# Will this change to a Trainium2 kernel pass its check?

The kernel runs 3 model parts in a row (pythia1b, helium, granmoe) on the 8 cores of one Trainium2 chip. It is written with Tile and Bass and kept as a source tree under src/, which a build step joins into one file. The check builds it, runs it in the instruction-level simulator with the race detector on, and compares the outputs with a reference. The source before the change passes.

## The change

~~~diff
--- a/src/granmoe/keys.py
+++ b/src/granmoe/keys.py
@@ -16,7 +16,9 @@
     return there
 def pad(k, s):
     t = k.gr.keys[2]
-    s.frees(k.pool.up(k.nc.gpsimd.memset(t[64:128], 0.0)), t)
+    there = k.pool.up(k.nc.gpsimd.memset(t[64:128], 0.0))
+    s.frees(there, t)
+    return there
 def pairs(k, s, which):
     return [pair(k, s, i) for i in which]
 
--- a/src/helium/gate.py
+++ b/src/helium/gate.py
@@ -11,14 +11,14 @@
 def products(k, s, gains, between):
     nc, p = k.nc, k.he
     banks = k.banks.hold(s, len(FF))
-    wait(nc.tensor, *(bank.free for bank in banks))
     for i in range(K - LAST):
         if i in between:
             between[i](k.pe.up(inst))
         wait(nc.tensor, gains[i], k.mark.get(("weights", i)))
         for f, bank in enumerate(banks):
+            if i == 0:
+                wait(nc.tensor, bank.free)
             inst = step(k, f, bank.f, i)
-    between[K - LAST](k.pe.up(inst))
     wait(nc.tensor, *gains[K - LAST:], k.mark["weights", K - LAST])
     marks = []
     for f, bank in enumerate(banks):
@@ -28,7 +28,7 @@
     s.frees(marks[-1], *p.w_gate, *p.w_up, *p.h)
     k.banks.release(banks)
     return list(zip(banks, marks))
-def finish(k, s, f, bank, done, root):
+def scale(k, f, bank, done, root):
     nc, p, n = k.nc, k.he, FF[f]
     g, u = p.g[f % 2], p.u[f % 2]
     wait(nc.vector, done, root, k.mark.get(("g", f % 2)))
@@ -36,9 +36,20 @@
     wait(nc.scalar, m)
     b = k.act.up(nc.scalar.activation(out=g[0:n], in_=g[0:n], func=ACT.Silu))
     bank.free = k.dve.up(nc.vector.tensor_tensor(out=u[0:n], in0=bank.f[0:n, ROWS:2 * ROWS], in1=p.root[0:n], op=ALU.mult))
-    wait(nc.vector, b, bank.free)
+    return b, bank.free
+def multiply(k, s, f, *marks):
+    nc, p, n = k.nc, k.he, FF[f]
+    g, u = p.g[f % 2], p.u[f % 2]
+    wait(nc.vector, *marks)
     there = k.dve.up(nc.vector.tensor_tensor(out=p.hid[f][0:n], in0=g[0:n], in1=u[0:n], op=ALU.mult))
     k.mark["g", f % 2] = there
     s.frees(there, p.hid[f], g, u, p.root)
-    s.frees(b, g)
+def finish(k, s, made, root):
+    before = None
+    for f, (bank, done) in enumerate(made):
+        marks = scale(k, f, bank, done, root)
+        if before:
+            multiply(k, s, *before)
+        before = (f, *marks)
+    multiply(k, s, *before)
 
--- a/src/schedule.py
+++ b/src/schedule.py
@@ -68,7 +68,7 @@
         up.tiles(k, s, LATE, (6, 7))
         s.frees(k.mark["scores"], p.q, p.k)
     with Section(k) as s:
-        k.stream.run(s, granmoe_load.cache(k, "v") + granmoe_load.projections(k))
+        k.stream.run(s, granmoe_load.cache(k, "v"))
         tables.residual(k, s)
         rotation.spread(k, s)
     rotation.emit(k)
@@ -93,37 +93,37 @@
     nc, p = k.nc, k.py
     with Section(k) as s:
         last = [(f, *up.product(k, s, EARLY, f)) for f in (5, 6, 7)]
-        up.finish(k, s, EARLY, *last[0])
+        for one in last:
+            up.finish(k, s, EARLY, *one)
         gains = helium_norm.gains(k, s, 0)
-        for one in last[1:]:
-            up.finish(k, s, EARLY, *one)
+        odd_weights(k, s, gains[0], last[-1][-1])
         gains += helium_norm.gains(k, s, 1)
         nc.scalar.preload_act_table(ACT.Sqrt)
         wait(nc.scalar, last[-1][-1])
         total = helium_norm.squares(k, s)
         roots = []
         made = gate.products(k, s, gains, {
-            3: lambda mark: odd_weights(k, s, mark),
-            9: lambda _: rows.turn(k, s, p.own[LATE], (0, 1), p.rows[LATE], p.rows[LATE][:, :, 0]),
-            12: lambda _: roots.append(helium_norm.root(k, s, total)),
+            6: lambda _: rows.turn(k, s, p.own[LATE], (0, 1), p.rows[LATE], p.rows[LATE][:, :, 0]),
+            10: lambda _: roots.append(helium_norm.root(k, s, total)),
         })
-        for f, (bank, done) in enumerate(made):
-            gate.finish(k, s, f, bank, done, roots[0])
+        gate.finish(k, s, made, roots[0])
     rows.send(k, p.late_rows, p.rows[LATE])
     with Section(k) as s:
-        keys.pad(k, s)
         down.tiles(k, s, EARLY, EVEN[:4])
         helium_down.tiles(k, s, range(8))
     k.x.scatter_parts(k.he.recv[0][:], k.he.part[0][:])
     with Section(k) as s:
         helium_down.tiles(k, s, range(8, 16))
         output.zeros(k, s)
-def odd_weights(k, s, mark):
-    wait(k.nc.sync, mark)
+def odd_weights(k, s, here, up_done):
+    wait(k.nc.sync, here)
     marks = k.stream.run(s, helium_load.gate_up(k, 1))
     for half in range(2):
         k.mark["weights", 8 + 4 * half] = marks[2 * half:2 * half + 2]
-    k.stream.run(s, helium_load.down(k) + granmoe_load.output(k) + granmoe_load.cache(k, "k"))
+    k.stream.run(s, helium_load.down(k) + granmoe_load.output(k))
+    wait(k.nc.gpsimd, up_done)
+    wait(k.nc.sync, keys.pad(k, s))
+    k.stream.run(s, granmoe_load.cache(k, "k") + granmoe_load.projections(k))
 def granmoe(k):
     p, he = k.py, k.he
     with Section(k) as s:
~~~

## Review

The diff moves the projections load and the pad into odd_weights, which already loaded the key cache, and returns a mark from keys.pad. This look, taken from the hunks of src/schedule.py, asks in what order the sections, tiles and loads around lines 60 to 129 run before the change.

~~~text
$ cat -n src/schedule.py | sed -n '50,129p'
50	        project.emit(k, s, vectors, more)
51	def attention_and_late_rows(k):
52	    p = k.py
53	    with Section(k) as s:
54	        k.stream.run(s, helium_load.gate_up(k, 0))
55	        rest = scores.emit(k, s)
56	        up.tiles(k, s, LATE, (0,))
57	        project.turn_values(k, s)
58	        for one in rest:
59	            scores.divide(k, s, *one)
60	        up.tiles(k, s, LATE, (1, 2))
61	        mix.turn(k, s, LATE)
62	        up.tiles(k, s, LATE, (3,))
63	        mix.values(k, s, LATE)
64	        up.tiles(k, s, LATE, (4,))
65	        mix.turn(k, s, EARLY)
66	        up.tiles(k, s, LATE, (5,))
67	        mix.values(k, s, EARLY)
68	        up.tiles(k, s, LATE, (6, 7))
69	        s.frees(k.mark["scores"], p.q, p.k)
70	    with Section(k) as s:
71	        k.stream.run(s, granmoe_load.cache(k, "v") + granmoe_load.projections(k))
72	        tables.residual(k, s)
73	        rotation.spread(k, s)
74	    rotation.emit(k)
75	    with Section(k) as s:
76	        down.tiles(k, s, LATE, EVEN)
77	    k.x.scatter_parts(p.recv[LATE][0][:], p.part[LATE][0][:])
78	    with Section(k) as s:
79	        down.tiles(k, s, LATE, ODD)
80	    k.x.scatter_parts(p.recv[LATE][1][:], p.part[LATE][1][:])
81	def late_exchange(k):
82	    p = k.py
83	    with Section(k) as s:
84	        up.tiles(k, s, EARLY, (0,))
85	        wait(k.nc.vector, k.mark["hid", EARLY, 0])
86	        fold.tile_on_dve(k, s, LATE, 0)
87	        up.tiles(k, s, EARLY, (1, 2, 3))
88	        fold.tile_on_dve(k, s, LATE, 1)
89	        up.tiles(k, s, EARLY, (4,))
90	    for j in range(2):
91	        k.x.gather_tiles(p.y[j][:], p.own[LATE][j][:])
92	def helium(k):
93	    nc, p = k.nc, k.py
94	    with Section(k) as s:
95	        last = [(f, *up.product(k, s, EARLY, f)) for f in (5, 6, 7)]
96	        up.finish(k, s, EARLY, *last[0])
97	        gains = helium_norm.gains(k, s, 0)
98	        for one in last[1:]:
99	            up.finish(k, s, EARLY, *one)
100	        gains += helium_norm.gains(k, s, 1)
101	        nc.scalar.preload_act_table(ACT.Sqrt)
102	        wait(nc.scalar, last[-1][-1])
103	        total = helium_norm.squares(k, s)
104	        roots = []
105	        made = gate.products(k, s, gains, {
106	            3: lambda mark: odd_weights(k, s, mark),
107	            9: lambda _: rows.turn(k, s, p.own[LATE], (0, 1), p.rows[LATE], p.rows[LATE][:, :, 0]),
108	            12: lambda _: roots.append(helium_norm.root(k, s, total)),
109	        })
110	        for f, (bank, done) in enumerate(made):
111	            gate.finish(k, s, f, bank, done, roots[0])
112	    rows.send(k, p.late_rows, p.rows[LATE])
113	    with Section(k) as s:
114	        keys.pad(k, s)
115	        down.tiles(k, s, EARLY, EVEN[:4])
116	        helium_down.tiles(k, s, range(8))
117	    k.x.scatter_parts(k.he.recv[0][:], k.he.part[0][:])
118	    with Section(k) as s:
119	        helium_down.tiles(k, s, range(8, 16))
120	        output.zeros(k, s)
121	def odd_weights(k, s, mark):
122	    wait(k.nc.sync, mark)
123	    marks = k.stream.run(s, helium_load.gate_up(k, 1))
124	    for half in range(2):
125	        k.mark["weights", 8 + 4 * half] = marks[2 * half:2 * half + 2]
126	    k.stream.run(s, helium_load.down(k) + granmoe_load.output(k) + granmoe_load.cache(k, "k"))
127	def granmoe(k):
128	    p, he = k.py, k.he
129	    with Section(k) as s:
~~~

Those lines show the old order: odd_weights loads down, output and the key cache inside the helium section, and the pad and projections run elsewhere. This look, from gr.keys and the loader names in the diff, asks where keys, projections and related tiles are allocated, loaded and read.

~~~text
$ grep -rnE 'gr\.(keys|w_|proj)|keys\b|def (cache|projections|gate_up|down|output|pad|run|frees|gains|squares|at|reuse)\b|w_gate|w_up' src
src/main.py:9:        "pythia1b_w_up": cols, "pythia1b_b_up": (SPLIT,), "pythia1b_w_down": rows,
src/main.py:10:        "helium_w_gate": cols, "helium_w_up": cols, "helium_w_down": rows,
src/schedule.py:6:from src.granmoe import keys, load as granmoe_load, mix as granmoe_mix, norm as granmoe_norm, output, project as granmoe_project
src/schedule.py:16:def run(tc, ins, outs):
src/schedule.py:114:        keys.pad(k, s)
src/schedule.py:155:        turned = keys.pairs(k, s, range(12))
src/common/stream.py:22:    def run(self, s, loads):
src/common/order.py:37:    def frees(self, mark, *tensors):
src/pythia1b/project.py:54:    keys = products(k, s, "w_k", (0, 1), ready)
src/pythia1b/project.py:66:    k0, k1 = (finish(k, s, j, *keys[j], p.k[:, j, :], k.col("pythia1b_b_k", j), 1.0, spread) for j in range(2))
src/pythia1b/project.py:83:    s.frees(keys[1][1], p.w_k)
src/pythia1b/plan.py:14:        self.w_up = [a("mlp", 8192 * (1 + i), f"w_up{i}", [P, 4, 1024], BF, (0, 6)) for i in range(4)]
src/pythia1b/up.py:11:    pairs = [(p.w_up[c // 4][:, c % 4, f * P:(f + 1) * P], p.hm[:, c, first:first + n]) for c in range(K)]
src/pythia1b/up.py:13:    s.frees(done, p.hm, *p.w_up)
src/pythia1b/scores.py:6:    keys = 192 if i < 2 else 384
src/pythia1b/scores.py:8:    out = bank.f[0:Q, 0:keys]
src/pythia1b/scores.py:11:        nc.tensor.matmul(out, lhsT=p.q[:, m, i * Q:(i + 1) * Q], rhs=p.k[:, m, 0:keys], start=m == 0, stop=False, skip_group_check=True)
src/pythia1b/scores.py:12:    done = k.pe.up(nc.tensor.matmul(bank.f[0:Q, i * Q:keys], lhsT=k.use(k.ident)[0:Q, 0:Q], rhs=k.mask[:, 0:keys - i * Q], start=False, stop=True, skip_group_check=True))
src/pythia1b/scores.py:13:    return bank, done, out, p.p[i][:, 0:keys], p.soft[:, i, :]
src/pythia1b/load.py:21:def projections(k):
src/pythia1b/load.py:29:    loads = [(t, t[:], quads(w("w_up")[512 * i:512 * i + 512, :])) for i, t in enumerate(p.w_up)]
src/granmoe/plan.py:14:        self.keys = [a("hm", 3072 * j, f"g_keys{j}", [P, 24, 64], BF, (8, 9)) for j in range(3)]
src/granmoe/load.py:8:def projections(k):
src/granmoe/load.py:13:def cache(k, which):
src/granmoe/load.py:14:    tensors = k.gr.keys if which == "k" else k.gr.v
src/granmoe/load.py:17:def output(k):
src/granmoe/load.py:18:    return [(k.gr.w_o, k.gr.w_o[:], k.ins["granmoe_w_o"][:, :])]
src/granmoe/keys.py:10:        src = p.keys[j][:, 2 * i:2 * i + 2, :].rearrange("p b e -> p (b e)")
src/granmoe/keys.py:14:    s.frees(done, *p.keys)
src/granmoe/keys.py:17:def pad(k, s):
src/granmoe/keys.py:18:    t = k.gr.keys[2]
src/build.py:68:        self.imports = list(dict.fromkeys([m for m, _, _ in self.names.values()] + list(self.modules.values())))
src/helium/norm.py:5:def gains(k, s, j):
src/helium/norm.py:10:def squares(k, s):
src/helium/gate.py:8:    for h, w in enumerate((p.w_gate, p.w_up)):
src/helium/gate.py:28:    s.frees(marks[-1], *p.w_gate, *p.w_up, *p.h)
src/helium/plan.py:6:        self.w_gate = [a("early", 28160 * j, f"w_gate{j}", [P, 8, UNITS], BF, (3, 8)) for j in range(2)]
src/helium/plan.py:7:        self.w_up = [a("early", 28160 * j + 14080, f"h_w_up{j}", [P, 8, UNITS], BF, (3, 8)) for j in range(2)]
src/helium/load.py:4:def gate_up(k, j):
src/helium/load.py:5:    both = ((k.he.w_gate[j], "helium_w_gate"), (k.he.w_up[j], "helium_w_up"))
(41 lines in all)
~~~

That grep placed g_keys in region hm from src/granmoe/plan.py line 14 with range (8, 9), and pythia's w_up in region mlp with range (0, 6). This look asks which bytes and ranges the granmoe projection weights, keys and output weights take.

~~~text
$ cat -n src/granmoe/plan.py | sed -n '1,45p'
1	from src.common.names import BF, F32, P
2	from src.granmoe.config import K, KEYS, PAIRS, ROWS
3	class Plan:
4	    def __init__(self, k):
5	        a = k.arena.place
6	        self.w_q = a("tail", 0, "g_w_q", [P, K, P], BF, (0, 10))
7	        self.w_kv = a("tail", 2048, "g_w_kv", [P, K, P], BF, (0, 10))
8	        self.rot = a("tail", 4096, "g_rot", [P, 3, P], BF, (0, 10))
9	        self.sel = a("small", 384, "g_sel", [P, 2, P], BF, (0, 6))
10	        self.swp = a("small", 896, "g_swp", [P, 2, P], BF, (0, 6))
11	        self.angles = a("tail", 4864, "g_angles", [P, 64], BF, (5, 6))
12	        self.angle_row = a("tail", 4992, "g_angle_row", [1, 64], BF, (0, 6))
13	        self.w_o = a("mlp", 36864, "g_w_o", [P, 1024], BF, (8, 10))
14	        self.keys = [a("hm", 3072 * j, f"g_keys{j}", [P, 24, 64], BF, (8, 9)) for j in range(3)]
15	        self.v = [a("att", 5376 + 3072 * j, f"g_v{j}", [P, 24, 64], BF, (5, 10)) for j in range(3)]
16	        self.kt = a("early", 0, "g_kt", [P, PAIRS, KEYS], BF, (9, 10))
17	        self.y1 = a("small", 0, "g_y1", [P, K, ROWS], BF, (0, 11))
18	        self.sq = a("early", 14720, "g_sq", [P, K, ROWS], BF, (10, 10))
19	        self.h = a("early", 15104, "g_h", [P, K, ROWS], BF, (10, 10))
20	        self.root = a("early", 15488, "g_root", [P, ROWS], F32, (10, 10))
21	        self.qkv = a("early", 15584, "g_qkv", [P, 2, ROWS], BF, (10, 10))
22	        self.qb = a("early", 15680, "g_qb", [P, PAIRS * 52], BF, (10, 10))
23	        self.vn = a("early", 16928, "g_vn", [ROWS, 64], BF, (10, 10))
24	        self.p = a("early", 17056, "g_p", [48, KEYS], BF, (10, 10))
25	        self.pt = a("early", 17728, "g_pt", [P, 3, 48], BF, (10, 10))
26	        self.mix = a("early", 18016, "g_mix", [P, ROWS], BF, (10, 10))
27	        self.y2 = a("early", 18112, "g_y2", [P, K, ROWS], BF, (11, 11))
28	        self.rows = a("early", 18496, "g_rows", [ROWS, 1024], BF, (11, 11))
29	        self.soft = a("early", 20544, "g_soft", [48, 4], F32, (10, 10))
30	        self.recv = a("small", 3072, "g_recv", [P, 8, 192], BF, (0, 11))
~~~

The same grep placed pythia's w_up at offsets of 8192 times (1 + i) in region mlp and left its neighbours unprinted. This look asks which other tiles of src/pythia1b/plan.py lie in regions hm and mlp, and with what ranges.

~~~text
$ cat -n src/pythia1b/plan.py | sed -n '1,50p'
1	from src.common.names import BF, F32, P
2	from src.pythia1b.config import FF_TILES, HALF, K, Q, ROWS
3	class Plan:
4	    def __init__(self, k):
5	        a = k.arena.place
6	        self.w_k = a("early", 0, "w_k", [P, K, 256], BF, (0, 2))
7	        self.w_q = a("early", 8192, "w_q", [P, K, 256], BF, (0, 2))
8	        self.w_v = a("early", 16384, "w_v", [P, K, 256], BF, (0, 2))
9	        self.x = [a("early", 24576 + 4096 * i, f"x{i}", [P, 2048], BF, (0, 1)) for i in range(3)]
10	        self.xt = a("early", 36864, "xt", [P, K, ROWS], BF, (1, 2))
11	        self.ha = a("early", 49152, "ha", [P, K, ROWS + 2], BF, (1, 2))
12	        self.hm = a("hm", 0, "hm", [P, K, ROWS + 2], BF, (1, 6))
13	        self.w_o = a("mlp", 0, "w_o", [P, 2, 2048], BF, (0, 10))
14	        self.w_up = [a("mlp", 8192 * (1 + i), f"w_up{i}", [P, 4, 1024], BF, (0, 6)) for i in range(4)]
15	        self.w_down = [a("mlp", 8192 * (5 + i), f"w_down{i}", [P, 2, 2048], BF, (0, 10)) for i in range(4)]
16	        self.stats = a("att", 14208, "stats", [P, 2, 4, 6], F32, (1, 2))
17	        self.sums = a("att", 14400, "sums", [P, 2], F32, (1, 2))
18	        self.junk = a("att", 5376, "junk", [P, 2048], BF, (1, 1))
19	        self.mv = a("att", 14496, "mv", [P, 2, 3], F32, (1, 2))
20	        self.var = a("att", 14528, "var", [P, 2, 2], F32, (1, 2))
21	        self.split = a("att", 14560, "split", [P, 2, 2, 3], BF, (1, 2))
22	        self.mean = a("part", 6144, "mean_bc", [P, ROWS], F32, (2, 8))
23	        self.root = a("part", 7680, "root_bc", [P, ROWS], F32, (2, 8))
24	        self.tmp = [a("part", 9216 + 1536 * i, f"tmp{i}", [P, ROWS], F32, (2, 2)) for i in range(2)]
25	        self.pre = [a("part", 9216 + 768 * i, f"pre{i}", [P, HALF], F32, (3, 8)) for i in range(4)]
26	        self.folded = a("const", 1632, "folded", [P, 14, 2], F32, (2, 6))
27	        self.up_bias = a("const", 1760, "up_bias", [P, FF_TILES, 2], F32, (2, 6))
28	        self.soft = a("const", 1536, "soft", [Q, 4, 4], F32, (3, 4))
29	        self.bias = a("const", 1600, "bias_od", [P, 2], F32, (0, 11))
30	        self.xc = a("att", 2304, "xc", [P, 3, 256], BF, (1, 6))
31	        self.angle_rows = a("att", 1536, "angle_rows", [Q, 2, P], BF, (0, 1))
32	        self.angles = a("part", 2048, "angles", [Q, 4, 4, 32], BF, (0, 2))
33	        self.xct = a("att", 0, "xct", [P, 2, ROWS], BF, (0, 11))
34	        self.cos = a("att", 3840, "cos", [64, ROWS], BF, (0, 2))
35	        self.sin = a("att", 4608, "sin", [64, ROWS], BF, (0, 2))
36	        self.k = a("att", 5376, "k", [P, 2, ROWS], BF, (2, 4))
37	        self.q = a("att", 6912, "q", [P, 2, ROWS], BF, (2, 4))
38	        self.v = a("att", 8448, "v", [P, 3, 256], BF, (2, 4))
39	        self.vt = a("part", 0, "vt", [P, 2, ROWS], BF, (2, 4))
40	        self.turn = a("att", 9984, "turn", [64, 2, ROWS], F32, (2, 2))
41	        self.p = [a("att", 9984 + 768 * i, f"p{i}", [Q, ROWS], BF, (3, 4)) for i in range(4)]
42	        self.pt = [a("att", 3840, "pt_early", [P, 2, HALF], BF, (4, 4)), a("att", 13056, "pt_late", [P, 3, HALF], BF, (4, 4))]
43	        self.mix = [a("att", 1536, "mix_early", [P, 2, HALF], BF, (4, 10)), a("att", 4608, "mix_late", [P, 2, HALF], BF, (4, 5))]
44	        self.hid = [[a("hid", 3072 * (1 - h) + 384 * f, f"hid{h}{f}", [P, HALF], BF, (4, 5) if h else (6, 10)) for f in range(FF_TILES)] for h in range(2)]
45	        self.part = [[a("part", 3072 * j, f"part{h}{j}", [P, 8, HALF], BF, (5, 6) if h else (9, 11)) for j in range(2)] for h in range(2)]
46	        self.recv = [None, [a("late", 3072 * j, f"recv1{j}", [P, 8, HALF], BF, (0, 6)) for j in range(2)]]
47	        self.recv[0] = [a(*at, f"recv0{j}", [P, 8, HALF], BF, life) for j, (at, life) in enumerate(((("att", 2304), (7, 11)), (("mlp", 24576), (10, 11))))]
48	        self.y = [a("late", 6144 + 3072 * j, f"y{j}", [P, 8, HALF], BF, (0, 10)) for j in range(2)]
49	        self.own = [[a("small", 6144 + 768 * (1 - h) + 384 * j, f"own{h}{j}", [P, HALF], BF, (5, 11)) for j in range(2)] for h in range(2)]
50	        self.seen = a("const", 1824, "seen", [1, 16], BF, (0, 1))
~~~

The plans put g_keys at bytes 0 to 9216 of hm, where pythia's hm also lives until phase 6, g_w_q and g_w_kv in tail and helium's gate and up weights in early. This look asks which tensors projections and cache load.

~~~text
$ cat -n src/granmoe/load.py | sed -n '1,30p'
1	from src.common.names import P
2	from src.granmoe.config import TILES
3	def tiles(ap):
4	    return ap.rearrange("(k p) n -> p k n", p=P)
5	def angles(k):
6	    t = k.gr.angle_row
7	    return [(t, t[:, 32 * i:32 * i + 32], k.ins[name][0:1, :]) for i, name in enumerate(("granmoe_cos", "granmoe_sin"))]
8	def projections(k):
9	    p = k.gr
10	    return [(p.w_q, p.w_q[:], tiles(k.ins["granmoe_w_q"][:, :])),
11	            (p.w_kv, p.w_kv[:, :, 0:64], tiles(k.ins["granmoe_w_k"][:, :])),
12	            (p.w_kv, p.w_kv[:, :, 64:128], tiles(k.ins["granmoe_w_v"][:, :]))]
13	def cache(k, which):
14	    tensors = k.gr.keys if which == "k" else k.gr.v
15	    src = k.ins[f"granmoe_{which}_past"]
16	    return [(tensors[j], tensors[j][0:n], src[:, 0, P * j:P * j + n, :].rearrange("b p e -> p b e")) for j, n in TILES]
17	def output(k):
18	    return [(k.gr.w_o, k.gr.w_o[:], k.ins["granmoe_w_o"][:, :])]
~~~

The earlier grep put k.stream.run at src/common/stream.py line 22, and the diff now waits on nc.sync between two of its runs. This look asks which engines start the loads, what semaphore counts them, and what each load waits for.

~~~text
$ cat -n src/common/stream.py | sed -n '1,60p'
1	from src.common.order import Count, wait
2	LANES = 8
3	class Stream:
4	    def __init__(self, k):
5	        self.nc = k.nc
6	        self.lanes = [Count(k.tc, f"lane{i}") for i in range(LANES)]
7	        self.last = [None] * LANES
8	        self.turn = 0
9	    def load(self, s, tensor, dst, src, queue=None):
10	        i = self.turn % LANES
11	        self.turn += 1
12	        queue = queue or self.nc.sync
13	        wait(queue, self.last[i])
14	        self.last[i] = self.lanes[i].up(queue.dma_start(out=dst, in_=src), by=16)
15	        s.frees(self.last[i], tensor)
16	        return self.last[i]
17	    def batch(self, s, count, loads, queue):
18	        for _, dst, src in loads:
19	            mark = count.up(queue.dma_start(out=dst, in_=src), by=16)
20	        s.frees(mark, *(tensor for tensor, _, _ in loads))
21	        return mark
22	    def run(self, s, loads):
23	        return [self.load(s, tensor, dst, src) for tensor, dst, src in loads]
~~~

The earlier grep put s.frees at src/common/order.py line 37; the diff passes it the pad's mark and drops the frees of g on the Silu mark in src/helium/gate.py. This look asks how Section, frees and wait turn marks into waits.

~~~text
$ cat -n src/common/order.py | sed -n '1,75p'
1	class Count:
2	    def __init__(self, tc, name):
3	        self.name, self.sem = name, tc.alloc_semaphore(name)
4	        self.n = 0
5	        self.entry = 0
6	        self.seen = {}
7	    def up(self, inst, after=None, by=1):
8	        if after is not None and after[1] > after[0].entry:
9	            inst.wait_op(after[0].sem, after[1] - after[0].entry, "sem-ge")
10	        inst.then_inc(self.sem, by)
11	        self.n += by
12	        return self, self.n
13	def flat(marks):
14	    for mark in marks:
15	        if isinstance(mark, list):
16	            yield from flat(mark)
17	        elif mark is not None:
18	            yield mark
19	def wait(engine, *marks):
20	    for mark in flat(marks):
21	        count, value = mark
22	        if value > count.entry and value > count.seen.get(engine, 0):
23	            engine.wait_ge(count.sem, value - count.entry)
24	            count.seen[engine] = value
25	class Section:
26	    def __init__(self, k):
27	        self.k, self.done, self.last, self.constants = k, {}, {}, {}
28	    def __enter__(self):
29	        for count in self.k.counts:
30	            count.entry = count.n
31	            count.seen = {}
32	        self.guard = self.k.tc.tile_critical(done=self.done)
33	        self.guard.__enter__()
34	        self.banks = {}
35	        self.k.section = self
36	        return self
37	    def frees(self, mark, *tensors):
38	        count, value = mark
39	        assert value > count.entry, "a mark from before this section"
40	        for t in tensors:
41	            before = self.last.get((t.name, count.name))
42	            self.last[t.name, count.name] = (count, max(value, before[1] if before else 0), t)
43	    def __exit__(self, *exc):
44	        if exc[0] is None:
45	            for bank in self.banks.values():
46	                for mark in flat([bank.free]):
47	                    if mark[1] > mark[0].entry:
48	                        self.frees(mark, bank.tensor)
49	            for count, value, t in self.last.values():
50	                self.done.setdefault((count.sem, value - count.entry), []).append(t[:])
51	            for count in self.k.counts:
52	                if count.n > count.entry:
53	                    self.done.setdefault((count.sem, count.n - count.entry), [])
54	            if self.done:
55	                self.done[next(iter(self.done))].extend(t[:] for t in self.constants.values())
56	            self.k.section = None
57	        return self.guard.__exit__(*exc)
~~~

The plan of pythia1b gives hm the range (1, 6), and the earlier grep showed up.py putting p.hm into its operand pairs at line 11 and passing it to s.frees at line 13; the diff waits on last[-1][-1] from up.product. This look asks what up.product returns last.

~~~text
$ cat -n src/pythia1b/up.py | sed -n '1,45p'
1	from src.common import matmul
2	from src.common.names import ACT, ALU, P
3	from src.common.order import wait
4	from src.pythia1b import norm
5	from src.pythia1b.config import HALF, K, LATE, columns
6	def product(k, s, half, f):
7	    p = k.py
8	    bank = k.banks.next(s)
9	    first = columns(half).start
10	    n = HALF + 2 if half == LATE else HALF
11	    pairs = [(p.w_up[c // 4][:, c % 4, f * P:(f + 1) * P], p.hm[:, c, first:first + n]) for c in range(K)]
12	    done = matmul.group(k, bank, bank.f[:, 0:n], pairs)
13	    s.frees(done, p.hm, *p.w_up)
14	    return bank, done
15	def finish(k, s, half, f, bank, done):
16	    nc, p = k.nc, k.py
17	    pre, kept, m = p.pre[f % 4], p.folded[:, 6 + f, :], None
18	    if half == LATE:
19	        wait(nc.vector, done)
20	        m = k.dve.up(nc.vector.tensor_tensor(out=kept, in0=bank.f[:, HALF:HALF + 2], in1=p.up_bias[:, f, :], op=ALU.add))
21	        s.frees(m, p.up_bias)
22	    m = norm.centre(k, bank, done, HALF, columns(half), pre, kept[:, 0:1], m, k.mark.get(("pre", f % 4)))
23	    wait(nc.scalar, m)
24	    there = k.act.up(nc.scalar.activation(out=p.hid[half][f][:], in_=pre[:], func=ACT.Gelu_apprx_tanh, bias=kept[:, 1:2], scale=1.0))
25	    k.mark["hid", half, f] = k.mark["pre", f % 4] = there
26	    s.frees(there, p.hid[half][f], pre, p.folded)
27	    s.frees(m, p.mean, p.root, p.folded)
28	def tiles(k, s, half, which):
29	    for f in which:
30	        finish(k, s, half, f, *product(k, s, half, f))
~~~

up.product returns the tensor-engine mark of f, which closes pad over hm if gpsimd waits for it. However g_w_o at mlp 36864 to 38912 lies inside w_up3 at 32768 to 40960, and its load comes before that wait. This look, from gains[0] in the diff, asks which engine produces gains[0] and what it waits for.

~~~text
$ cat -n src/helium/norm.py | sed -n '1,40p'
1	from src.common import rms, setup
2	from src.common.names import ACT, ALU
3	from src.common.order import wait
4	from src.helium.config import EPS, K, ROWS
5	def gains(k, s, j):
6	    nc, p = k.nc, k.he
7	    marks = [k.dve.up(nc.vector.tensor_scalar_mul(p.h[j][:, r, :], k.py.y[j][:, r, :], k.col("helium_g_m", 2 * r + j))) for r in range(8)]
8	    s.frees(marks[-1], k.py.y[j])
9	    return marks
10	def squares(k, s):
11	    nc, p = k.nc, k.he
12	    read, total = [None, None], None
13	    for c in range(4):
14	        j, r = divmod(4 * c, 8)
15	        sq, acc = p.sq[c % 2], p.acc[min(c, 1)]
16	        wait(nc.scalar, read[c % 2])
17	        there = k.act.up(nc.scalar.activation(out=sq[:], in_=k.py.y[j][:, r:r + 4, :], func=ACT.Square))
18	        s.frees(there, k.py.y[j])
19	        wait(nc.vector, there, total)
20	        read[c % 2] = total = k.dve.up(nc.vector.tensor_tensor(out=acc[:], in0=sq[:, 0:2, :], in1=sq[:, 2:4, :], op=ALU.add))
21	        if c:
22	            total = k.dve.up(nc.vector.tensor_tensor(out=p.acc[0][:], in0=p.acc[0][:], in1=acc[:], op=ALU.add), after=total)
23	    total = k.dve.up(nc.vector.tensor_tensor(out=p.sums[:], in0=p.acc[0][:, 0, :], in1=p.acc[0][:, 1, :], op=ALU.add), after=total)
24	    s.frees(total, *p.sq, *p.acc)
25	    return total
26	def root(k, s, total):
27	    p = k.he
28	    bank = k.banks.next(s)
29	    done = rms.add_squares(k, bank.f[:, 0:ROWS], [p.sums[:]], True, True, bank.free, total)
30	    s.frees(done, p.sums)
31	    there = rms.inverse_root(k, bank, done, bank.f[:, 0:ROWS], p.root[:], 128 * K, setup.eps_column(k, EPS), ACT.Silu)
32	    s.frees(there, p.root)
33	    return there
~~~

src/granmoe/load.py showed that projections writes w_q and w_kv, both in region tail, and helium's gate and up weights lie in early. This look asks which helium tiles lie in tail, mlp, hm or early and how the odd half and the down weights overlap other live tiles.

~~~text
$ cat -n src/helium/plan.py | sed -n '1,35p'
1	from src.common.names import BF, F32, P
2	from src.helium.config import FF, ROWS, UNITS
3	class Plan:
4	    def __init__(self, k):
5	        a = k.arena.place
6	        self.w_gate = [a("early", 28160 * j, f"w_gate{j}", [P, 8, UNITS], BF, (3, 8)) for j in range(2)]
7	        self.w_up = [a("early", 28160 * j + 14080, f"h_w_up{j}", [P, 8, UNITS], BF, (3, 8)) for j in range(2)]
8	        self.w_down = [a("mlp", 8192 * (1 + i), f"h_w_down{i}", [P, 2, 2048], BF, (8, 9)) for i in range(3)]
9	        self.w_down.append(a("mlp", 32768, "h_w_down3", [P, 1, 2048], BF, (8, 9)))
10	        self.g = [a("early", 56320 + 768 * i, f"g{i}", [P, ROWS], F32, (8, 8)) for i in range(2)]
11	        self.u = [a("early", 57856 + 768 * i, f"u{i}", [P, ROWS], F32, (8, 8)) for i in range(2)]
12	        self.root = a("early", 59392, "root", [P, ROWS], F32, (8, 8))
13	        self.sq = [a("hm", 9216 + 1536 * i, f"sq{i}", [P, 4, ROWS], BF, (8, 8)) for i in range(2)]
14	        self.acc = [a("small", at, f"h_acc{i}", [P, 2, ROWS], F32, (8, 8)) for i, at in enumerate((9472, 1408))]
15	        self.sums = a("small", 11008, "h_sums", [P, ROWS], BF, (8, 8))
16	        self.seen = a("small", 9472, "h_seen", [1, 16], BF, (10, 10))
17	        self.h = [a("part", 3072 * j, f"h{j}", [P, 8, ROWS], BF, (8, 8)) for j in range(2)]
18	        self.hid = [a("hid", 384 * f, f"h_hid{f}", [P, ROWS], BF, (8, 9)) for f in range(len(FF))]
19	        self.part = [a("part", 6144 + 3072 * j, f"h_part{j}", [P, 8, ROWS], BF, (9, 10)) for j in range(2)]
20	        self.recv = [a("late", 3072 * j, f"h_recv{j}", [P, 8, ROWS], BF, (9, 11)) for j in range(2)]
21	        self.own = [a("small", 7680 + 384 * j, f"h_own{j}", [P, ROWS], BF, (10, 11)) for j in range(2)]
22	        self.rows = a("mlp", 8192, "h_rows", [96, 2, 2, 8, P], BF, (10, 11))
~~~

gains runs on nc.vector; h_w_down at mlp 8192 to 36864 also lies over pythia's w_up, and no helium tile lies in tail. This look, from the projections load the diff moves, asks who reads w_q and w_kv, what n is for key tile 2, who else lies in tail and hm, and which counts a Section resets.

~~~text
$ grep -rnE 'w_kv|w_q\b|TILES = |KEYS = |LAST = |"hm"|"tail"|counts|gpsimd|rotation|def centre' src
src/main.py:6:        "pythia1b_w_q": cols, "pythia1b_w_k": cols, "pythia1b_w_v": cols, "pythia1b_w_o": rows,
src/main.py:11:        "granmoe_w_q": cols, "granmoe_w_k": cols, "granmoe_w_v": cols, "granmoe_w_o": rows,
src/schedule.py:7:from src.granmoe import rotation, scores as granmoe_scores
src/schedule.py:40:        wait(k.nc.gpsimd, k.mark["x", 2])
src/schedule.py:41:        s.frees(k.pool.up(k.nc.gpsimd.memset(k.py.seen[:], 0.0)), k.py.seen)
src/schedule.py:45:        for name, marks in zip(("w_k", "w_q", "w_v"), (k.stream.run(s, w) for w in load.projections(k))):
src/schedule.py:73:        rotation.spread(k, s)
src/schedule.py:74:    rotation.emit(k)
src/common/arena.py:9:    "hm": 12352,
src/common/arena.py:13:    "tail": 5120,
src/common/order.py:29:        for count in self.k.counts:
src/common/order.py:51:            for count in self.k.counts:
src/common/constants.py:3:    nc.gpsimd.memset(t, 1.0)
src/common/constants.py:5:    nc.gpsimd.affine_select(out=t, in_=t, pattern=[[-1, n]], compare_op=ALU.is_equal, fill=0.0, base=0, channel_multiplier=1)
src/common/constants.py:7:    nc.gpsimd.memset(t, 0.0)
src/common/constants.py:8:    nc.gpsimd.affine_select(out=t, in_=t, pattern=[[-1, 2 * rows]], compare_op=ALU.is_ge, fill=-(2.0**100), base=0, channel_multiplier=1)
src/common/constants.py:10:    nc.gpsimd.memset(t, 0.0)
src/common/constants.py:12:    nc.gpsimd.affine_select(out=t, in_=t, pattern=[[-1, n]], compare_op=ALU.not_equal, fill=-1.0, base=-half, channel_multiplier=1)
src/common/constants.py:13:    nc.gpsimd.affine_select(out=t, in_=t, pattern=[[-1, n]], compare_op=ALU.not_equal, fill=1.0, base=half, channel_multiplier=1)
src/common/kernel.py:14:        self.counts = [self.pe, self.act, self.dve, self.pool, *self.small, *self.stream.lanes]
src/pythia1b/norm.py:72:def centre(k, bank, done, n, rows, tmp, weight, *marks):
src/pythia1b/config.py:6:HEAD_TILES, FF_TILES = 2, 8
src/pythia1b/project.py:17:    w = {"w_k": p.w_k, "w_q": p.w_q, "w_v": p.w_v}[name]
src/pythia1b/project.py:61:    (q0,) = products(k, s, "w_q", (0,))
src/pythia1b/project.py:63:    (q1,) = products(k, s, "w_q", (1,))
src/pythia1b/project.py:84:    s.frees(q1[1], p.w_q)
src/pythia1b/plan.py:7:        self.w_q = a("early", 8192, "w_q", [P, K, 256], BF, (0, 2))
src/pythia1b/plan.py:12:        self.hm = a("hm", 0, "hm", [P, K, ROWS + 2], BF, (1, 6))
src/pythia1b/load.py:12:    p, pool = k.py, k.nc.gpsimd
src/pythia1b/load.py:24:            for t, n in ((p.w_k, "w_k"), (p.w_q, "w_q"), (p.w_v, "w_v"))]
src/pythia1b/rotary.py:11:    wait(nc.gpsimd, there, angles, k.mark.get("turned"))
src/pythia1b/rotary.py:12:    own = k.pool.up(nc.gpsimd.tensor_tensor(out=p.turn[:, 0, :], in0=t[0:TURNED, 0, :], in1=p.cos[:], op=ALU.mult))
src/pythia1b/rotary.py:15:    wait(nc.gpsimd, own, bank.free)
src/pythia1b/rotary.py:16:    k.mark["turned"] = k.pool.up(nc.gpsimd.tensor_tensor(out=t[0:TURNED, 0, :], in0=p.turn[:, 0, :], in1=p.turn[:, 1, :], op=ALU.add))
src/granmoe/mix.py:5:TILES = [(0, 128), (1, 128), (2, 65)]
src/granmoe/config.py:3:KEYS = 321
src/granmoe/config.py:4:TILES = [(0, 128), (1, 128), (2, 64)]
src/granmoe/project.py:8:    for i, w in enumerate((p.w_q, p.w_kv)):
src/granmoe/project.py:13:    s.frees(done, p.h, p.w_q, p.w_kv)
src/granmoe/plan.py:6:        self.w_q = a("tail", 0, "g_w_q", [P, K, P], BF, (0, 10))
(60 lines in all)
~~~

src/pythia1b/up.py line 22 hands done, the tensor-engine mark, to norm.centre, which comes before gains[0] under the change for f 5, 6 and 7. This look asks whether centre makes nc.vector wait for done, which decides whether gains[0] is ordered after the last read of w_up.

~~~text
$ cat -n src/pythia1b/norm.py | sed -n '1,75p'
1	from src.common import evacuate, matmul, setup, transpose, warm
2	from src.common.names import ACT, ALU, P
3	from src.common.order import wait
4	from src.pythia1b.config import EPS, K, ROWS
5	def statistics(k, i):
6	    nc, p = k.nc, k.py
7	    for c in range(4):
8	        m = k.dve.up(nc.vector.bn_stats(out=p.stats[:, i, c, :], in_=p.x[i][:, 512 * c:512 * c + 512]))
9	    return k.dve.up(nc.vector.bn_aggr(out=p.var[:, i, :], in_=p.stats[:, i]), after=m)
10	def statistics_on_act(k, s):
11	    nc, p = k.nc, k.py
12	    act = nc.scalar
13	    m = k.act.up(act.activation(out=p.junk[:], in_=p.x[2][:], func=ACT.Copy, accum_out=p.sums[:, 0:1]))
14	    m = k.act.up(act.activation(out=p.mv[:, 1, 2:3], in_=p.sums[:, 0:1], func=ACT.Copy, scale=-1.0 / 2048), after=m)
15	    m = k.act.up(act.activation(out=p.junk[:], in_=p.x[2][:], func=ACT.Square, bias=p.mv[:, 1, 2:3], scale=1.0, accum_out=p.sums[:, 1:2]), after=m)
16	    s.frees(m, p.junk, p.sums)
17	    return m
18	def turn(k, s, i, h, reader):
19	    nc, p = k.nc, k.py
20	    bank = k.banks.next(s)
21	    first = lambda c: 512 * (2 * h + c // 4) + c % 4
22	    pairs = [(bank.b[:, c * P:(c + 1) * P], p.x[i][:, first(c):first(c) + 509:4]) for c in range(8)]
23	    done = transpose.into(k, bank, pairs, P)
24	    k.mark["xt", i, h] = evacuate.copy(k, reader, bank, done, p.xt[:, 8 * h:8 * h + 8, i * P:(i + 1) * P], bank.b.rearrange("p (c t) -> p c t", c=8))
25	    s.frees(bank.free, p.xt)
26	    return done
27	def emit(k, s):
28	    nc, p = k.nc, k.py
29	    act, dve = nc.scalar, nc.vector
30	    warm.fill(k, s, 20)
31	    statistics(k, 0)
32	    for i in range(3):
33	        turned = [turn(k, s, i, h, dve if i == 2 and h == 0 else act) for h in range(2)]
34	        s.frees(turned[1], p.x[i])
35	        if i == 1:
36	            vectors = k.vectors[0].turn(s)
37	            for t, at in ((p.ha, 0), (p.hm, 32)):
38	                cols = k.vectors[0].cols[:, at:at + 2 * K].rearrange("p (v c) -> p c v", v=2)
39	                more = k.dve.up(dve.tensor_copy(out=t[:, :, ROWS:], in_=cols), after=vectors)
40	                s.frees(more, t)
41	        if i < 2:
42	            warm.fill(k, s, (6, 16)[i])
43	    return vectors, more
44	def root(k, s, first, last):
45	    nc, p = k.nc, k.py
46	    eps = setup.eps_column(k, EPS)
47	    wait(nc.scalar, first)
48	    k.act.up(nc.scalar.activation(out=p.mv[:, 0, 0:2], in_=p.var[:, :, 1], func=ACT.Sqrt, bias=eps, scale=1.0))
49	    rooted = k.act.up(nc.scalar.activation(out=p.mv[:, 0, 2:3], in_=p.sums[:, 1:2], func=ACT.Sqrt, bias=eps, scale=1.0 / 2048), after=last)
50	    nc.scalar.preload_act_table(ACT.Exp)
51	    k.dve.up(nc.vector.tensor_scalar_mul(p.mv[:, 1, 0:2], p.var[:, :, 0], -1.0), after=first)
52	    m = k.dve.up(nc.vector.reciprocal(out=p.mv[:, 0, :], in_=p.mv[:, 0, :]), after=rooted)
53	    m = k.dve.up(nc.vector.tensor_copy(out=p.split[:, :, 0, :], in_=p.mv[:]), after=m)
54	    m = k.dve.up(nc.vector.tensor_tensor(out=p.split[:, :, 1, :], in0=p.mv[:], in1=p.split[:, :, 0, :], op=ALU.subtract), after=m)
55	    s.frees(m, p.var, p.mv, p.split)
56	    return m
57	def spread(k, s, m):
58	    nc, p = k.nc, k.py
59	    marks = []
60	    for v, out, engine in ((1, p.mean, nc.scalar), (0, p.root, nc.scalar)):
61	        bank = k.banks.next(s)
62	        wait(nc.tensor, bank.free, m)
63	        for i in range(3):
64	            for part in range(2):
65	                column = p.split[:, v, part, i:i + 1].to_broadcast([P, P])
66	                inst = nc.tensor.matmul(bank.f[:, P * i:P * (i + 1)], lhsT=column, rhs=k.use(k.ident)[:], start=part == 0, stop=part == 1)
67	        done = k.pe.up(inst)
68	        marks.append(evacuate.copy(k, engine, bank, done, out[:], bank.f[:, 0:ROWS]))
69	        s.frees(done, p.split)
70	        s.frees(marks[-1], out)
71	    return marks
72	def centre(k, bank, done, n, rows, tmp, weight, *marks):
73	    nc, p = k.nc, k.py
74	    wait(nc.vector, done, *marks)
75	    bank.free = m = k.dve.up(nc.vector.scalar_tensor_tensor(out=tmp[:, 0:n], in0=p.mean[:, rows], scalar=weight, in1=bank.f[:, 0:n], op0=ALU.mult, op1=ALU.add))
~~~

src/pythia1b/norm.py lines 74 to 75 do make nc.vector wait for done, which puts gains[0] behind the last read of w_up. src/granmoe/config.py gives key tile 2 64 rows, and w_q and w_kv show up in src/granmoe/project.py; the cut list leaves src/granmoe/rotation.py and bank choice unread. Does the check confirm the forecast?

## Verdict

1. The change starts odd_weights at gains[0], pads the keys before their load, moves the projections load into helium, and overlaps gate scaling with the multiply. The old odd loads waited on a tensor mark passed at step 3 of gate.products.
2. The heaviest risk is mlp: h_w_down covers 8192 to 36864 and g_w_o starts at 36864, inside w_up at 8192 to 40960. up.finish now precedes gains[0] for f 5, 6 and 7. norm.centre makes nc.vector wait for done (norm.py 74), and gains run on nc.vector, so sync starts after the last w_up read. Closed.
3. Keys lie at hm 0 to 9216 inside hm's space. The pad waits on the tensor mark of f 7, and sync waits on the pad. The pad writes rows 64 to 127, the load rows 0 to 63 (config.py 4). sq starts at 9216. Closed.
4. g and u: scale(f) waits on the mark of multiply(f-2), emitted before it; multiply waits on the Silu and bank marks. Closed; the dropped frees is implied by multiply's mark.
5. pool and the stream lanes are in counts (kernel.py 14), so their marks reset with each section.
6. Moved bank waits still precede each bank's first product.
7. Open: rotation.py might read w_q or w_kv at schedule line 74, before the new load; project.py is the reader shown. The bank choice inside products is unread too. Each is likely harmless.

Forecast: passes.

## The check

~~~text
tile_stack_pythia1b_helium_granmoe.py: 49 modules, 1517 lines
Relative error of output 0 in the simulator: 3.685e-03
Relative error of output 1 in the simulator: 4.546e-03
Relative error of output 2 in the simulator: 4.607e-03
1 passed
~~~

## What the pass rests on

The check passed, as forecast, without showing why. Of the new waits, the one of gpsimd on up_done stands alone before the memset of key tile 2 over hm. This look, from the arena.place calls of the plans, asks how tiles that share bytes are made.

~~~text
$ cat -n src/common/arena.py | sed -n '1,60p'
1	from concourse import mybir
2	from src.common.names import BF, F32
3	REGIONS = {
4	    "const": 2752,
5	    "late": 12288,
6	    "small": 12064,
7	    "mlp": 73728,
8	    "early": 61504,
9	    "hm": 12352,
10	    "att": 14592,
11	    "hid": 6144,
12	    "part": 12288,
13	    "tail": 5120,
14	}
15	class Arena:
16	    def __init__(self, nc):
17	        self.nc = nc
18	        self.base, at = (nc.sbuf_base + 31) // 32 * 32, 0
19	        self.guard = nc.sbuf_tensor("arena", [128, sum(REGIONS.values())], mybir.dt.uint8)
20	        self.guard.__enter__()
21	        self.start = {}
22	        for name, size in REGIONS.items():
23	            self.start[name] = at
24	            at += size
25	        self.placed = []
26	    def close(self):
27	        self.guard.__exit__(None, None, None)
28	    def place(self, region, at, name, shape, dtype, phases):
29	        size = {BF: 2, F32: 4}[dtype]
30	        for n in shape[1:]:
31	            size *= n
32	        assert at % 32 == 0 and at + size <= REGIONS[region], (name, at, size, REGIONS[region])
33	        lo = self.start[region] + at
34	        for other, a, b, life in self.placed:
35	            if lo < b and a < lo + size:
36	                assert phases[0] > life[1] or life[0] > phases[1], f"{name} {phases} meets {other} {life}"
37	        self.placed.append((name, lo, lo + size, phases))
38	        return self.nc.alloc_sbuf_tensor_at(name, shape, dtype, offset=self.base + lo)
~~~

arena.place asserts alignment, fit and that the declared phases of tiles sharing bytes do not meet, and allocates at a raw offset; it makes no waits itself. Removing the gpsimd wait on up_done would leave the pad over hm unordered with the reads. This look asks which library files hold the read check and the race detector, to name the likely failure.

~~~text
$ grep -rnE 'potentially conflicting|RaceCondition|class .*Race|detect_race|race_detect' lib/concourse
(library or docs, not printed)
~~~

The grep pointed to lib/concourse/race_detector.pyi line 41 for RaceCondition and line 112 for the detector; its lines showed no text of the read check. The arena lines show no order by themselves. Does the changed kernel still pass when gpsimd no longer waits on up_done?

The wait of gpsimd on up_done in odd_weights holds the memset of g_keys2, hm bytes 6144 to 9216, until the tensor engine has read hm for f 7 of the early up product. gains[0] holds sync and, in gate.products, the tensor engine, but not gpsimd. Without the wait, nothing in the lines read orders the memset after the reads of f 5 to 7 in the same section, so the memset can overwrite hm while those products still need it.

~~~diff
--- a/src/schedule.py
+++ b/src/schedule.py
@@ -121,7 +121,6 @@
     for half in range(2):
         k.mark["weights", 8 + 4 * half] = marks[2 * half:2 * half + 2]
     k.stream.run(s, helium_load.down(k) + granmoe_load.output(k))
-    wait(k.nc.gpsimd, up_done)
     wait(k.nc.sync, keys.pad(k, s))
     k.stream.run(s, granmoe_load.cache(k, "k") + granmoe_load.projections(k))
 def granmoe(k):
~~~

The check should fail in the simulator. Likely a RaceCondition between the gpsimd memset of g_keys2 and a tensor-engine read of hm, or else a read of hm bytes last written through g_keys2.

~~~text
tile_stack_pythia1b_helium_granmoe.py: 49 modules, 1516 lines
E   concourse.bass_interp.WorkerRaceCondition: Worker process crashed during simulation: 2 (exit code 1), 4 (exit code 1), 5 (exit code 1), 6 (exit code 1), 8 (exit code 1)
E   Worker 2 raised bass_rust.RaceCondition: Single-core race (core 1)
E   WRITE(timed_kernel/g_keys2_239) without proper synchronization with prior op READ(timed_kernel/hm_111) which is PE instruction #663, but this WRITE is only synchronized with PE instructions through #622.
E   Prior Instruction I-1595 :  PE Matmult out=[dt.float32@bank3_set:[[512, 128], [1, 192]]] in=[dt.bfloat16@timed_kernel/hm_111_set+3088:[[6176, 128], [1, 192]], dt.bfloat16@timed_kernel/w_up2_115_set+896:[[4096, 128], [1, 128]]] start_tensor_calc=False stop_tensor_calc=False tile_size=(128, 128) tile_position=(0, 0)  layer=timed_kernel
E   Current Instruction I-1637 :  PL Memset wait:S[Pool_88]>=31 out=[dt.bfloat16@timed_kernel/g_keys2_239_set+98304:[[1536, 64], [1, 1536]]] mode=Const constant=0  update:S[pool]++1 layer=timed_kernel
E   Prior READ AP: PhysicalAccessPattern(ap=[[6176, 128], [1, 192]], offset=3088, dtype=dt.bfloat16, dynamic_ap_info=None, memref='timed_kernel/hm_111', memsetref='timed_kernel/hm_111_set', shape_register=None, bass_ap=None)
E   Current WRITE AP: PhysicalAccessPattern(ap=[[1536, 64], [1, 1536]], offset=98304, dtype=dt.bfloat16, dynamic_ap_info=None, memref='timed_kernel/g_keys2_239', memsetref='timed_kernel/g_keys2_239_set', shape_register=None, bass_ap=None)
E   Shadow view of prior READ:1016
E   Shadow view of current WRITE:1062
E   Prior Instruction Traceback:
E     File "test_sim_stack_pythia1b_helium_granmoe.py", line 1161, in test_tile_stack_pythia1b_helium_granmoe
E       _rtest()
E     File "test_sim_stack_pythia1b_helium_granmoe.py", line 867, in test_tile_stack_pythia1b_helium_granmoe
E       _ret = tile_stack_pythia1b_helium_granmoe_kernel(tc, ins, outs)
E     File "src/main.py:15, in tile_stack_pythia1b_helium_granmoe_kernel
E       schedule__run(tc, ins, outs)
E     File "src/schedule.py:28, in schedule__run
E       schedule__helium(k)
E     File "src/schedule.py:95, in schedule__helium
E       last = [(f, *pythia1b_up__product(k, s, pythia1b_config__EARLY, f)) for f in (5, 6, 7)]
E     File "src/pythia1b/up.py:12, in pythia1b_up__product
E       done = common_matmul__group(k, bank, bank.f[:, 0:n], pairs)
E     File "src/common/matmul.py:7, in common_matmul__group
E       inst = nc.tensor.matmul(out, lhsT=left, rhs=right, start=i == 0, stop=i == last)
E   Current Instruction Traceback:
E     File "test_sim_stack_pythia1b_helium_granmoe.py", line 1161, in test_tile_stack_pythia1b_helium_granmoe
E       _rtest()
E     File "test_sim_stack_pythia1b_helium_granmoe.py", line 867, in test_tile_stack_pythia1b_helium_granmoe
E       _ret = tile_stack_pythia1b_helium_granmoe_kernel(tc, ins, outs)
E     File "src/main.py:15, in tile_stack_pythia1b_helium_granmoe_kernel
E       schedule__run(tc, ins, outs)
E     File "src/schedule.py:28, in schedule__run
E       schedule__helium(k)
E     File "src/schedule.py:99, in schedule__helium
E       schedule__odd_weights(k, s, gains[0], last[-1][-1])
E     File "src/schedule.py:124, in schedule__odd_weights
E       common_order__wait(k.nc.sync, granmoe_keys__pad(k, s))
E     File "src/granmoe/keys.py:19, in granmoe_keys__pad
E       there = k.pool.up(k.nc.gpsimd.memset(t[64:128], 0.0))
E   caused by RuntimeError: in instruction I-1637: OpDebugInfo(OpDebugInfoData { op_name: None, tensorizer_id: None, filename: Some("tile_stack_pythia1b_helium_granmoe.py"), lineno: Some(531), bass_funcname: Some("granmoe_keys__pad"), kernel_name: Some("test_tile_stack_pythia1b_helium_granmoe:timed_kernel"), 
E   (The other workers' errors are in this exception's `raised`, and on stderr.)
1 failed
~~~

## Why

In src/schedule.py, odd_weights makes gpsimd wait on up_done, the tensor-engine mark of up.product for f 7, before keys.pad clears rows 64 to 127 of g_keys2, which shares bytes of region hm with pythia's hm. With that wait alone removed, the run ended in a RaceCondition on core 1: the memset's write was synchronized with PE instructions only through #622, while the prior read of hm was #663, a matmul of up.product. The runs do not isolate the other orders, such as gains[0] behind norm.centre's wait before the loads over w_up, or the reuse of g and u in src/helium/gate.py. In these versions, the g_keys2 memset held in the section after the last early up products, or in their section behind a wait on their last mark, and raced in their section without that wait.

Read before the verdict: src/schedule.py:50-129, src/granmoe/plan.py:1-45, src/pythia1b/plan.py:1-50, src/granmoe/load.py:1-30, src/common/stream.py:1-60, src/common/order.py:1-75, src/pythia1b/up.py:1-45, src/helium/norm.py:1-40, src/helium/plan.py:1-35, src/pythia1b/norm.py:1-75.
